# Will this change to a Trainium2 kernel pass its check?

The kernel runs 3 model parts in a row (granite350, mixerl, yuan) on the 8 cores of one Trainium2 chip. It is written with Tile and Bass and kept as a source tree under src/, which a build step joins into one file. The check builds it, runs it in the instruction-level simulator with the race detector on, and compares the outputs with a reference. The source before the change passes.

## The change

~~~diff
--- a/src/common/arena.py
+++ b/src/common/arena.py
@@ -2,7 +2,7 @@
 from src.common.isa import BANK, BF, F32, P
 CONSTS = {
     "ident": ((128,), BF), "mask": ((128,), BF), "mask_t": ((2, 128), BF), "ones": ((128,), F32), "neg": ((128,), F32),
-    "onesb": ((128,), BF), "negb": ((128,), BF), "half": ((8,), F32), "rows": ((128,), BF), "cols": ((36,), F32),
+    "onesb": ((128,), BF), "negb": ((128,), BF), "half": ((8,), F32), "rows": ((128,), BF), "cols": ((60,), F32),
 }
 GRANITE_W = {"g_wo": ((8, 128), BF), "g_wgu": ((8, 512), BF), "g_wd": ((2, 1024), BF)}
 MIXER_W = {"m_wtu": ((3, 512), BF), "m_wtd": ((4, 384), BF), "m_wup": ((8, 512), BF), "m_wdn": ((4, 1024), BF), "m_vec": ((5, 128), BF)}
@@ -17,7 +17,7 @@
     "g_nm": ((2,), BF), "g_p": ((8, 2, 128), BF), "g_rs": ((2,), F32), "g_mixn": ((128,), BF),
 }
 GRANITE_FFN = {
-    "g_xs": ((8, 128), BF), "g_mix": ((8, 128), BF), "g_mixg": ((3, 8, 128), BF), "g_x1n": ((8, 128), F32), "g_x1b": ((128,), BF),
+    "g_xs": ((8, 128), BF), "g_mix": ((8, 128), BF), "g_mixg": ((3, 8, 128), BF), "g_x1n": ((8, 128), F32), "g_x1b": ((2, 128), BF),
     "g_junk1": ((8, 128), BF), "g_x1": ((8, 65), F32), "g_x1g": ((3, 8, 65), F32), "g_hr": ((8,), F32), "g_cc": ((8,), F32),
     "g_th": ((256,), F32), "g_tmp": ((256,), F32), "g_hid": ((256,), BF), "g_hidt": ((2, 128), BF),
 }
--- a/src/common/columns.py
+++ b/src/common/columns.py
@@ -1,13 +1,15 @@
 from src.common.isa import BF
-ROWS = {"g_a": 0, "g_m": 8, "b_tu": 9, "b_td": 13, "b_up": 16, "y_g": 20}
-COUNT = 36
-def turn(k, bank, at):
+ROWS = {"g_a": 0, "g_m": 32, "b_tu": 33, "b_td": 37, "b_up": 40, "y_g": 44}
+GROUPS = [(0, 8), (32, 60)]
+COUNT = 60
+def turn(k, g, bank, at):
     nc, m = k.nc, k.t
     pe, act, dve, pool = at
-    turned = bank[:].bitcast(BF)[:, 0:COUNT]
-    nc.tensor.transpose(turned, m.rows[0:COUNT, :], m.ident[0:COUNT, 0:COUNT]).then_inc(k.pe, 1)
+    a, b = GROUPS[g]
+    turned = bank[:].bitcast(BF)[:, 0 : b - a]
+    nc.tensor.transpose(turned, m.rows[a:b, :], m.ident[a:b, a:b]).then_inc(k.pe, 1)
     nc.vector.wait_ge(k.pe, pe + 1)
-    nc.vector.tensor_copy(m.cols[:], turned).then_inc(k.dve, 1)
+    nc.vector.tensor_copy(m.cols[:, a:b], turned).then_inc(k.dve, 1)
     return pe + 1, act, dve + 1, pool
 def col(k, name, i=0):
     return k.t.cols[:, ROWS[name] + i : ROWS[name] + i + 1]
--- a/src/common/parts.py
+++ b/src/common/parts.py
@@ -1,6 +1,7 @@
 from src.common import exchange, pe as group
 from src.common.isa import P
 SLOTS, PIECES = 3, 15
+GRANITE, MIXER, YUAN = (0, 1, 2, 3, 4, 8, 9, 10), (5, 6, 7), (11, 12, 13, 14)
 def spread(k, q, at, banks, left):
     nc, s = k.nc, q % SLOTS
     pe, act, dve, pool = at
--- a/src/granite350/ffn.py
+++ b/src/granite350/ffn.py
@@ -44,7 +44,7 @@
     for half, b in enumerate(banks):
         nc.tensor.wait_ge(*left["bank", b])
         group.product(nc, k.banks[b][:], [(m.g_hidt[:, j], m.g_wd[:, j, half * 512 : half * 512 + 512]) for j in range(2)]).then_inc(k.pe, 1)
-    at = parts.spread(k, t, (pe + 2, act, dve, pool), banks, left)
+    at = parts.spread(k, parts.GRANITE[t], (pe + 2, act, dve, pool), banks, left)
     if t + SLOTS < TILES:
         nc.gpsimd.wait_ge(*left["x1 read", t])
         exchange.credit(k, k.x1_ok[s])
--- a/src/granite350/finish.py
+++ b/src/granite350/finish.py
@@ -4,13 +4,13 @@
 from src.granite350.config import RESIDUAL
 def add(k, t, at, left):
     nc, m = k.nc, k.t
-    pe, act, dve, pool = parts.collect(k, t, at, GATE[0], left)
+    pe, act, dve, pool = parts.collect(k, parts.GRANITE[t], at, GATE[0], left)
     nc.vector.wait_ge(k.pe, pe)
     nc.vector.scalar_tensor_tensor(out=m.g_y[:, t], in0=k.banks[GATE[0]][:, 0:P], scalar=RESIDUAL, in1=m.g_x1n[:, t], op0=A.mult, op1=A.add).then_inc(k.dve, 1)
     left["y0", t] = left["bank", GATE[0]] = (k.dve, dve + 1)
     nc.gpsimd.wait_ge(k.dve, dve + 1)
     to, slot, landed = (m.g_yall0, t, k.y0_in[0]) if t < 3 else (m.g_yall1, t - 3, k.y0_in[1])
     exchange.gather(k, to[:, slot], m.g_y[:, t], landed)
-    parts.release(k, t, left)
+    parts.release(k, parts.GRANITE[t], left)
     return pe, act, dve + 1, pool
 
--- a/src/granite350/output.py
+++ b/src/granite350/output.py
@@ -25,7 +25,7 @@
     nc.vector.wait_ge(k.pe, pe + 1)
     nc.vector.scalar_tensor_tensor(out=m.g_x1n[:, t], in0=b, scalar=RESIDUAL, in1=m.g_xs[:, t], op0=A.mult, op1=A.add).then_inc(k.dve, 1)
     nc.vector.wait_ge(k.dve, dve + 1)
-    nc.vector.tensor_copy(m.g_x1b[:], m.g_x1n[:, t]).then_inc(k.dve, 1)
+    nc.vector.tensor_copy(m.g_x1b[:, t % 2], m.g_x1n[:, t]).then_inc(k.dve, 1)
     nc.scalar.wait_ge(k.dve, dve + 1)
     stat = m.g_x1[:, t, 64:65]
     nc.scalar.activation(out=m.g_junk1[:, t], in_=m.g_x1n[:, t], func=F.Square, scale=2.0**-4, accum_out=stat).then_inc(k.act, 1)
@@ -38,7 +38,8 @@
     b = k.banks[GATE[1]][:].bitcast(BF)[:, 0:P]
     nc.tensor.wait_ge(*left["x1", t])
     nc.tensor.wait_ge(*left["bank", GATE[1]])
-    group.turn(nc, b, [m.g_x1b[:]], m.ident).then_inc(k.pe, 1)
+    group.turn(nc, b, [m.g_x1b[:, t % 2]], m.ident).then_inc(k.pe, 1)
+    nc.scalar.wait_ge(*left["columns"])
     nc.scalar.wait_ge(k.pe, pe + 1)
     nc.scalar.activation(out=m.g_x1[:, t, 0:64].bitcast(BF), in_=b, func=F.Copy, scale=columns.col(k, "g_m")).then_inc(k.act, 1)
     left["bank", GATE[1]] = (k.act, act + 1)
--- a/src/granite350/plan.py
+++ b/src/granite350/plan.py
@@ -7,8 +7,9 @@
     "granite350_w_gate": (None, ALL), "granite350_w_up": (None, ALL), "granite350_w_down": (ALL, None), "granite350_g_m": (ALL,),
 }
 FIRST = 0
-LOAD = {"xs": 1, "rows": 2, "wqkv": 3, "rows of others": 7, "cs": 9, "wo": 15, "wgu": 18, "wd": 22}
+LOAD = {"xs": 1, "rows": 2, "wqkv": 3, "cs": 9, "wo": 15, "wgu": 18, "wd": 22}
 X = [0, 6, 8, 16, 17, 20, 21, 23]
+ROWS_OF_OTHERS = [7, 11, 12, 13, 14]
 STATS = [(0, 3), (3, 8)]
 COUNT = 24
 def loads(k):
--- a/src/granite350/prepare.py
+++ b/src/granite350/prepare.py
@@ -2,14 +2,14 @@
 from src.common.arena import PEAKS
 from src.common.isa import A
 from src.common.stream import RING
-from src.granite350.plan import LOAD
+from src.granite350.plan import LOAD, ROWS_OF_OTHERS
 def fold(k, at, left):
     nc, m = k.nc, k.t
     nc.tensor.wait_ge(*left["ident"])
-    for n in (2, 7, 11, 12, 13, 14):
-        nc.tensor.wait_ge(k.ring[n % RING], 16 * (n // RING + 1))
-    pe, act, dve, pool = columns.turn(k, k.banks[PEAKS], at)
-    left["columns"] = left["bank", PEAKS] = (k.dve, dve)
+    n = LOAD["rows"]
+    nc.tensor.wait_ge(k.ring[n % RING], 16 * (n // RING + 1))
+    pe, act, dve, pool = columns.turn(k, 0, k.banks[PEAKS], at)
+    left["bank", PEAKS] = (k.dve, dve)
     for n in range(LOAD["wqkv"], LOAD["wqkv"] + 3):
         nc.vector.wait_ge(k.ring[n % RING], 16 * (n // RING + 1))
     nc.vector.wait_ge(k.dve, dve)
@@ -17,4 +17,12 @@
         nc.vector.tensor_scalar(out=m.g_wqkv[:, c], in0=m.g_wqkv[:, c], scalar1=columns.col(k, "g_a", c), scalar2=None, op0=A.mult).then_inc(k.dve, 1)
     left["w_qkv"] = (k.dve, dve + 8)
     return pe, act, dve + 8, pool
+def others(k, at, left):
+    nc = k.nc
+    for n in ROWS_OF_OTHERS:
+        nc.tensor.wait_ge(k.ring[n % RING], 16 * (n // RING + 1))
+    nc.tensor.wait_ge(*left["bank", PEAKS])
+    at = columns.turn(k, 1, k.banks[PEAKS], at)
+    left["columns"] = left["bank", PEAKS] = (k.dve, at[2])
+    return at
 
--- a/src/mixerl/channels.py
+++ b/src/mixerl/channels.py
@@ -2,7 +2,7 @@
 from src.common.arena import HIDDEN, MIXED_UP
 from src.common.isa import A, BF, F, P
 from src.common.stream import RING
-from src.mixerl.config import FIRST_PIECE, TILES
+from src.mixerl.config import TILES
 from src.mixerl.plan import LOAD
 def hand_out(k, at, left):
     nc, m = k.nc, k.t
@@ -54,5 +54,5 @@
                 nc.tensor.wait_ge(*left["hid", j])
             mm = nc.tensor.matmul(k.banks[b][:], lhsT=m.m_hid[:, j, i * P : i * P + P], rhs=m.m_wdn[:, j, half * 512 : half * 512 + 512], start=j == 0, stop=j == 3)
         mm.then_inc(k.pe, 1)
-    return parts.spread(k, FIRST_PIECE + i, (pe + 2, act, dve, pool), banks, left)
+    return parts.spread(k, parts.MIXER[i], (pe + 2, act, dve, pool), banks, left)
 
--- a/src/mixerl/config.py
+++ b/src/mixerl/config.py
@@ -1,4 +1,3 @@
 TOKENS, TILES = 384, 3
 EPS = 1e-6
-FIRST_PIECE = 8
 
--- a/src/mixerl/finish.py
+++ b/src/mixerl/finish.py
@@ -1,11 +1,10 @@
 from src.common import exchange, parts, pe as group
 from src.common.arena import HIDDEN, MIXED_UP
 from src.common.isa import A, BF, F, P
-from src.mixerl.config import FIRST_PIECE
 def add(k, i, at, left):
     nc, m = k.nc, k.t
     bank = MIXED_UP[i % 2]
-    pe, act, dve, pool = parts.collect(k, FIRST_PIECE + i, at, bank, left)
+    pe, act, dve, pool = parts.collect(k, parts.MIXER[i], at, bank, left)
     nc.vector.wait_ge(*left["x2 + b"])
     nc.vector.wait_ge(k.pe, pe)
     nc.vector.tensor_tensor(out=m.m_y[:, i], in0=k.banks[bank][:, 0:P], in1=m.m_x2[:, i], op=A.add).then_inc(k.dve, 1)
@@ -14,7 +13,7 @@
 def send(k, i, at, left):
     k.nc.gpsimd.wait_ge(*left["y1", i])
     exchange.gather(k, k.t.m_yall[:, i], k.t.m_y[:, i], k.y1_in)
-    parts.release(k, FIRST_PIECE + i, left)
+    parts.release(k, parts.MIXER[i], left)
     return at
 def hand_over(k, i, at, left):
     nc, m = k.nc, k.t
--- /dev/null
+++ b/src/order.py
@@ -0,0 +1,23 @@
+ORDER = [
+    ("consts",), ("turn", 0), ("prepare",), ("squares", 0), ("scales", 0), ("turn", 1), ("project", 0), ("others",), ("squares", 1), ("project", 1),
+    ("split", 0), ("peak", 0, 0), ("split", 1), ("turn", 2), ("scales", 1), ("row", 0), ("turn", 3), ("peak", 1, 0), ("project", 2), ("weights", 0),
+    ("norm", 0), ("row", 1), ("split", 2), ("project", 3), ("mix", 0), ("peak", 2, 0), ("send", 0), ("weights", 1), ("norm", 1), ("split", 3),
+    ("peak", 2, 1), ("turn", 4), ("mix", 1), ("turn", 5), ("send", 1), ("row", 2), ("resid", 0), ("project", 4), ("rturn", 0), ("peak", 3, 0),
+    ("weights", 2), ("norm", 2), ("peak", 3, 1), ("resid", 1), ("project", 5), ("row", 3), ("rturn", 1), ("mix", 2), ("split", 4), ("gate", 0),
+    ("turn", 6), ("peak", 4, 0), ("weights", 3), ("peak", 4, 1), ("norm", 3), ("hturn", 0), ("send", 2), ("split", 5), ("peak", 4, 2), ("resid", 2),
+    ("down", 0), ("peak", 4, 3), ("rturn", 2), ("mix", 3), ("row", 4), ("gate", 1), ("peak", 5, 0), ("fold", 0), ("project", 6), ("hturn", 1),
+    ("peak", 5, 1), ("weights", 4), ("split", 6), ("norm", 4), ("peak", 5, 2), ("down", 1), ("peak", 5, 3), ("mix", 4), ("turn", 7), ("row", 5),
+    ("gate", 2), ("peak", 6, 0), ("project", 7), ("fold", 1), ("send", 3), ("hturn", 2), ("peak", 6, 1), ("send", 4), ("weights", 5), ("add", 1),
+    ("peak", 6, 2), ("down", 2), ("peak", 6, 3), ("split", 7), ("row", 6), ("norm", 5), ("add", 0), ("peak", 7, 0), ("resid", 3), ("mix", 5),
+    ("peak", 7, 1), ("resid", 4), ("rturn", 3), ("peak", 7, 2), ("mstat", 0, 1), ("add", 2), ("peak", 7, 3), ("mstat", 0, 0), ("mstat", 0, 2),
+    ("send", 5), ("weights", 6), ("row", 7), ("norm", 6), ("gate", 3), ("mcenter", 0), ("mix", 6), ("mscale", 0), ("weights", 7), ("send", 6),
+    ("rturn", 4), ("hturn", 3), ("mup",), ("norm", 7), ("mix", 7), ("resid", 5), ("down", 3), ("mdn", 0), ("mdn", 1), ("mstat", 1, 0), ("mdn", 2),
+    ("send", 7), ("mstat", 1, 1), ("mstat", 1, 2), ("gate", 4), ("hturn", 4), ("mcenter", 1), ("add", 3), ("mscale", 1), ("rturn", 5), ("resid", 6),
+    ("mout",), ("resid", 7), ("down", 4), ("gate", 5), ("rturn", 6), ("hturn", 5), ("fold", 2), ("rturn", 7), ("add", 4), ("fold", 3), ("fold", 4),
+    ("mcup", 2), ("mcup", 3), ("fold", 5), ("mcup", 0), ("mcup", 1), ("mcdn", 0), ("mcdn", 1), ("gate", 6), ("mbias",), ("madd", 0), ("fold", 6),
+    ("msend", 0), ("down", 5), ("madd", 1), ("mhand", 0), ("hturn", 6), ("mcdn", 2), ("msend", 1), ("down", 6), ("mhand", 1), ("gate", 7),
+    ("hturn", 7), ("madd", 2), ("msend", 2), ("down", 7), ("add", 6), ("add", 5), ("fold", 7), ("add", 7), ("yscale", 0), ("ygate", 0, 0),
+    ("ygate", 0, 1), ("yhid", 0, 0), ("yhid", 0, 1), ("yscale", 1), ("ygate", 1, 1), ("yturn", 0), ("ygate", 1, 0), ("yhid", 1, 1), ("yhid", 1, 0),
+    ("ydn", 0, 0), ("yturn", 1), ("ydn", 0, 1), ("ydn", 1, 0), ("yadd", 0, 0), ("ydn", 1, 1), ("yadd", 0, 1), ("yadd", 1, 0), ("yadd", 1, 1),
+]
+
--- a/src/schedule.py
+++ b/src/schedule.py
@@ -1,9 +1,10 @@
-from src.common import consts, exchange, stream
+from src import order
+from src.common import consts, stream
 from src.granite350 import attend, ffn, finish as granite_finish, front, output, plan as granite_plan, prepare, scales
 from src.mixerl import channels, finish as mixer_finish, norm, plan as mixer_plan, tokens
 from src.yuan import down, fold, gate, plan as yuan_plan
 STEPS = {
-    "consts": consts.emit, "prepare": prepare.fold, "squares": scales.squares, "scales": scales.scales, "turn": front.turn, "project": front.project, "split": front.split,
+    "consts": consts.emit, "prepare": prepare.fold, "others": prepare.others, "squares": scales.squares, "scales": scales.scales, "turn": front.turn, "project": front.project, "split": front.split,
     "peak": attend.peak, "row": attend.row, "weights": attend.weights, "norm": attend.norm, "mix": attend.mix, "send": output.send_mix,
     "resid": output.residual, "rturn": output.turn, "gate": ffn.gate, "hturn": ffn.turn, "down": ffn.down, "add": granite_finish.add,
     "mstat": norm.stats, "mcenter": norm.center, "mscale": norm.scale, "mup": tokens.up, "mdn": tokens.down,
@@ -11,28 +12,6 @@
     "mhand": mixer_finish.hand_over, "msend": mixer_finish.send,
     "fold": fold.fold, "yscale": gate.scales, "ygate": gate.gate, "yhid": gate.hidden, "yturn": gate.turn, "ydn": down.down, "yadd": down.add,
 }
-def front_of(t):
-    return [("project", t), ("split", t), *[("peak", t, j) for j in range(len(attend.jobs(t)))], ("row", t), ("weights", t), ("norm", t), ("mix", t), ("send", t)]
-ORDER = [("consts",), ("squares", 0), ("turn", 0), ("prepare",), ("squares", 1), ("scales", 0), ("turn", 1), ("scales", 1)]
-for _t in range(8):
-    ORDER += [*front_of(_t), ("fold", _t)]
-    if _t < 6:
-        ORDER += [("turn", _t + 2)]
-    if _t > 1:
-        ORDER += [("resid", _t - 2), ("rturn", _t - 2)]
-    if _t > 3:
-        ORDER += [("gate", _t - 4), ("hturn", _t - 4), ("down", _t - 4)]
-    if _t > 4:
-        ORDER += [("add", _t - 5)]
-ORDER += [("mstat", 0, 0), ("mstat", 0, 1), ("mstat", 0, 2), ("mcenter", 0), ("mscale", 0), ("mup",), ("mdn", 0), ("mdn", 1), ("mdn", 2)]
-ORDER += [("mstat", 1, 0), ("mstat", 1, 1), ("mstat", 1, 2), ("mcenter", 1), ("mscale", 1), ("mout",), ("mbias",)]
-ORDER += [("resid", 6), ("rturn", 6), ("gate", 4), ("hturn", 4), ("down", 4), ("mcup", 0), ("resid", 7), ("rturn", 7), ("add", 3)]
-for _t in range(5, 8):
-    ORDER += [("gate", _t), ("hturn", _t), ("down", _t), ("mcup", _t - 4), ("add", _t - 1)]
-ORDER += [("add", 7), ("mcdn", 0), ("mcdn", 1), ("mcdn", 2)]
-ORDER += [("madd", 0), ("mhand", 0), ("madd", 1), ("mhand", 1), ("msend", 0), ("msend", 1), ("madd", 2), ("msend", 2)]
-ORDER += [("yscale", 0), ("yscale", 1), ("ygate", 0, 0), ("yhid", 0, 0), ("ygate", 0, 1), ("yhid", 0, 1), ("ygate", 1, 0), ("yhid", 1, 0), ("yturn", 0)]
-ORDER += [("ygate", 1, 1), ("yhid", 1, 1), ("ydn", 0, 0), ("ydn", 0, 1), ("yturn", 1), ("yadd", 0, 0), ("ydn", 1, 0), ("yadd", 0, 1), ("ydn", 1, 1), ("yadd", 1, 0), ("yadd", 1, 1)]
 def run(k):
     stream.issue(k, granite_plan.loads(k), granite_plan.FIRST)
     stream.issue(k, mixer_plan.loads(k), mixer_plan.FIRST)
@@ -40,7 +19,7 @@
     left["yuan loads"] = yuan_plan.loads(k)
     stream.issue(k, left["yuan loads"][0:8], yuan_plan.FIRST)
     at = (0, 0, 0, 0)
-    for what, *args in ORDER:
+    for what, *args in order.ORDER:
         at = STEPS[what](k, *args, at, left)
     return at
 
--- a/src/yuan/config.py
+++ b/src/yuan/config.py
@@ -2,5 +2,4 @@
 EPS = 1e-6
 HIDDEN = 688
 BLOCKS = [(j * 128, min(128, 688 - j * 128)) for j in range(6)]
-FIRST_PIECE = 11
 
--- a/src/yuan/down.py
+++ b/src/yuan/down.py
@@ -1,7 +1,7 @@
 from src.common import exchange, parts, pe as group
 from src.common.isa import A, P
 from src.common.stream import RING
-from src.yuan.config import BLOCKS, FIRST_PIECE
+from src.yuan.config import BLOCKS
 from src.yuan.plan import LOAD
 def down(k, i, h, at, left):
     nc, m = k.nc, k.t
@@ -14,10 +14,10 @@
         cols = slice(h * 1024 + q * 512, h * 1024 + q * 512 + 512)
         nc.tensor.wait_ge(*left["bank", b])
         group.product(nc, k.banks[b][:], [(m.y_hidt[0:n, i, j], m.y_wd[0:n, j, cols]) for j, (_, n) in enumerate(BLOCKS)]).then_inc(k.pe, 1)
-    return parts.spread(k, FIRST_PIECE + 2 * i + h, (pe + 2, act, dve, pool), banks, left)
+    return parts.spread(k, parts.YUAN[2 * i + h], (pe + 2, act, dve, pool), banks, left)
 def add(k, i, h, at, left):
     nc, m = k.nc, k.t
-    q, bank = FIRST_PIECE + 2 * i + h, 4 * i + 1 + h
+    q, bank = parts.YUAN[2 * i + h], 4 * i + 1 + h
     pe, act, dve, pool = parts.collect(k, q, at, bank, left)
     nc.vector.wait_ge(k.pe, pe)
     nc.vector.tensor_tensor(out=m.y_y[:, i, h], in0=k.banks[bank][:, 0:P], in1=m.m_y[:, i], op=A.add).then_inc(k.dve, 1)
~~~

## Review

The diff renumbers the pieces handed to parts.spread, parts.collect and parts.release (new tuples GRANITE, MIXER, YUAN) and replaces the order of all steps. Starting from that hunk in src/common/parts.py: which slots, semaphores and counts depend on the piece number q?

~~~text
$ cat -n src/common/parts.py | sed -n '1,60p'
1	from src.common import exchange, pe as group
2	from src.common.isa import P
3	SLOTS, PIECES = 3, 15
4	def spread(k, q, at, banks, left):
5	    nc, s = k.nc, q % SLOTS
6	    pe, act, dve, pool = at
7	    if q >= SLOTS:
8	        nc.vector.wait_ge(k.parts_ok[s], exchange.CREDIT * (q // SLOTS))
9	        nc.scalar.wait_ge(k.parts_ok[s], exchange.CREDIT * (q // SLOTS))
10	    nc.vector.wait_ge(k.pe, pe - 1)
11	    nc.vector.tensor_copy(k.t.part[:, s, 0:512], k.banks[banks[0]][:]).then_inc(k.dve, 1)
12	    nc.scalar.wait_ge(k.pe, pe)
13	    nc.scalar.copy(k.t.part[:, s, 512:1024], k.banks[banks[1]][:]).then_inc(k.act, 1)
14	    left["bank", banks[0]], left["bank", banks[1]] = (k.dve, dve + 1), (k.act, act + 1)
15	    nc.gpsimd.wait_ge(k.dve, dve + 1)
16	    nc.gpsimd.wait_ge(k.act, act + 1)
17	    exchange.scatter(k, k.t.parts[:, s], k.t.part[:, s], k.parts_in[s])
18	    return pe, act + 1, dve + 1, pool
19	def collect(k, q, at, bank, left):
20	    nc, s = k.nc, q % SLOTS
21	    nc.tensor.wait_ge(k.parts_in[s], exchange.PIECE * (q // SLOTS + 1))
22	    nc.tensor.wait_ge(*left["bank", bank])
23	    group.total(nc, k.banks[bank][:, 0:P], k.t.parts[:, s], k.t.ident).then_inc(k.pe, 1)
24	    left["parts read", q] = (k.pe, at[0] + 1)
25	    return at[0] + 1, at[1], at[2], at[3]
26	def release(k, q, left):
27	    if q + SLOTS < PIECES:
28	        k.nc.gpsimd.wait_ge(*left["parts read", q])
29	        exchange.credit(k, k.parts_ok[q % SLOTS])
~~~

parts.py lines 5 to 9 and 27 to 29 show that piece q shares slot q % 3 and waits for the credits of piece q-3. By the new order each release precedes the piece three later. Hazards to follow: slot credits, single tiles rewritten early, cols rows, memory overlap, banks, arrival counts. In the Yuan steps that the new order interleaves (yscale, ygate, yhid, yturn), which waits guard tiles and banks?

~~~text
$ cat -n src/yuan/gate.py | sed -n '1,75p'
1	from src.common import exchange, pe as group, rms, swiglu
2	from src.common.isa import BF, P
3	from src.yuan.config import BLOCKS, EPS, HIDDEN
4	HALF = HIDDEN // 2
5	def scales(k, i, at, left):
6	    m = k.t
7	    sums = m.y_g[:, :, P + i : P + i + 1].rearrange("p r o -> p (r o)")
8	    at = rms.gate_scales(k, at, sums, m.y_hr[:, i : i + 1], m.y_cc[:, i : i + 1], EPS, (k.yt_in, exchange.PIECE))
9	    left["y scales", i] = at[3]
10	    return at
11	def gate(k, i, h, at, left):
12	    nc, m = k.nc, k.t
13	    pe, act, dve, pool = at
14	    x = [m.y_g[:, r, 64 * i : 64 * i + 64].bitcast(BF) for r in range(8)]
15	    nc.tensor.wait_ge(k.fold, 16)
16	    nc.tensor.wait_ge(k.yt_in, exchange.PIECE)
17	    for b, c in ((4 * i + h, h * HALF), (4 * i + 2 + h, HIDDEN + h * HALF)):
18	        nc.tensor.wait_ge(*left["bank", b])
19	        group.product(nc, k.banks[b][:, 0:HALF], [(x[r], m.y_w[:, r, c : c + HALF]) for r in range(8)]).then_inc(k.pe, 1)
20	    left["gates", i, h] = pe
21	    return pe + 2, act, dve, pool
22	def hidden(k, i, h, at, left):
23	    m, cols, pe = k.t, slice(h * HALF, h * HALF + HALF), left["gates", i, h]
24	    b = [k.banks[4 * i + 2 * j + h][:, 0:HALF] for j in range(2)]
25	    scaled = left["y scales", i]
26	    at = swiglu.activate(k, at, b[0], b[1], m.y_hr[:, i : i + 1], m.y_cc[:, i : i + 1], m.y_th[:, i, cols], m.y_tmp[:, i, cols], m.y_hid[:, i, cols], (scaled, scaled, pe + 1, pe + 2))
27	    left["bank", 4 * i + h] = left["bank", 4 * i + 2 + h] = left["y hidden", i, h] = (k.dve, at[2])
28	    return at
29	def turn(k, i, at, left):
30	    nc, m = k.nc, k.t
31	    pe, act, dve, pool = at
32	    b = k.banks[4 * i][:].bitcast(BF)
33	    nc.tensor.wait_ge(*left["y hidden", i, 1])
34	    group.turn(nc, b, [m.y_hid[:, i, a : a + n] for a, n in BLOCKS], m.ident).then_inc(k.pe, 1)
35	    nc.scalar.wait_ge(k.pe, pe + 1)
36	    nc.scalar.copy(m.y_hidt[:, i, 0:5].rearrange("p j n -> p (j n)"), b[:, 0:640]).then_inc(k.act, 1)
37	    nc.scalar.copy(m.y_hidt[0:48, i, 5], b[0:48, 640:768]).then_inc(k.act, 1)
38	    left["y turned", i] = left["bank", 4 * i] = (k.act, act + 2)
39	    return pe + 1, act + 2, dve, pool
~~~

On the tensor engine, yturn waits only for left["y hidden", i, 1] (gate.py line 33), while it reads both halves of y_hid and overwrites bank 4*i (lines 32 to 34). The new order runs yhid 1 1 before yhid 1 0 and has ydn 0 0 between them and yturn 1, so the wait may no longer cover half 0. Which banks does ydn 0 0, from the diff's hunk in src/yuan/down.py, wait for on the tensor engine?

~~~text
$ cat -n src/yuan/down.py | sed -n '1,45p'
1	from src.common import exchange, parts, pe as group
2	from src.common.isa import A, P
3	from src.common.stream import RING
4	from src.yuan.config import BLOCKS, FIRST_PIECE
5	from src.yuan.plan import LOAD
6	def down(k, i, h, at, left):
7	    nc, m = k.nc, k.t
8	    pe, act, dve, pool = at
9	    banks = (4 * i + 1, 4 * i + 2) if h == 0 else (4 * i + 3, 4 * i)
10	    for n in range(LOAD["wd"], LOAD["wd"] + 6):
11	        nc.tensor.wait_ge(k.ring[n % RING], 16 * (n // RING + 1))
12	    nc.tensor.wait_ge(*left["y turned", i])
13	    for q, b in enumerate(banks):
14	        cols = slice(h * 1024 + q * 512, h * 1024 + q * 512 + 512)
15	        nc.tensor.wait_ge(*left["bank", b])
16	        group.product(nc, k.banks[b][:], [(m.y_hidt[0:n, i, j], m.y_wd[0:n, j, cols]) for j, (_, n) in enumerate(BLOCKS)]).then_inc(k.pe, 1)
17	    return parts.spread(k, FIRST_PIECE + 2 * i + h, (pe + 2, act, dve, pool), banks, left)
18	def add(k, i, h, at, left):
19	    nc, m = k.nc, k.t
20	    q, bank = FIRST_PIECE + 2 * i + h, 4 * i + 1 + h
21	    pe, act, dve, pool = parts.collect(k, q, at, bank, left)
22	    nc.vector.wait_ge(k.pe, pe)
23	    nc.vector.tensor_tensor(out=m.y_y[:, i, h], in0=k.banks[bank][:, 0:P], in1=m.m_y[:, i], op=A.add).then_inc(k.dve, 1)
24	    left["bank", bank] = (k.dve, dve + 1)
25	    nc.gpsimd.wait_ge(k.dve, dve + 1)
26	    exchange.gather(k, (m.y_yall0, m.y_yall1)[i][:, h], m.y_y[:, i, h], k.y2_in[i])
27	    parts.release(k, q, left)
28	    return pe, act, dve + 1, pool
~~~

down.py lines 9 to 15 show that ydn 0 0 waits for left["y turned", 0] and banks 1 and 2, last set (gate.py line 27) by yhid 0 1 and yhid 0 0; neither reaches yhid 1 0. gate.py line 26 calls swiglu.activate. Which engine writes y_hid and reads the banks there, and does anything in it hold the tensor engine?

~~~text
$ cat -n src/common/swiglu.py | sed -n '1,50p'
1	from src.common.isa import A, F
2	def activate(k, at, g, u, half_r, scale, th, tmp, out, ready):
3	    nc = k.nc
4	    pe, act, dve, pool = at
5	    nc.scalar.wait_ge(k.pool, ready[0])
6	    nc.scalar.wait_ge(k.pe, ready[2])
7	    nc.scalar.activation(out=th, in_=g, func=F.Tanh, scale=half_r).then_inc(k.act, 1)
8	    nc.vector.wait_ge(k.act, act + 1)
9	    nc.vector.scalar_tensor_tensor(out=tmp, in0=th, scalar=1.0, in1=g, op0=A.add, op1=A.mult).then_inc(k.dve, 1)
10	    nc.vector.wait_ge(k.pool, ready[1])
11	    nc.vector.wait_ge(k.pe, ready[3])
12	    nc.vector.wait_ge(k.dve, dve + 1)
13	    nc.vector.scalar_tensor_tensor(out=out, in0=u, scalar=scale, in1=tmp, op0=A.mult, op1=A.mult).then_inc(k.dve, 1)
14	    return pe, act + 1, dve + 2, pool
~~~

swiglu.py lines 5 to 13 wait and compute on the scalar and vector engines; none of them holds the tensor engine. gate.py line 34 and down.py line 16 use the module src/common/pe.py under the name group. Does group.turn or group.product carry a wait of its own that could order yturn 1 after yhid 1 0?

~~~text
$ cat -n src/common/pe.py | sed -n '1,50p'
1	def product(nc, out, pairs):
2	    for i, (lhs, rhs) in enumerate(pairs):
3	        last = nc.tensor.matmul(out, lhsT=lhs, rhs=rhs, start=i == 0, stop=i == len(pairs) - 1)
4	    return last
5	def turn(nc, out, blocks, ident):
6	    at = 0
7	    for b in blocks:
8	        rows, cols = b.shape
9	        last = nc.tensor.transpose(out[0:cols, at : at + rows], b, ident[0:rows, 0:rows])
10	        at += rows
11	    return last
12	def total(nc, out, parts, ident):
13	    return product(nc, out, [(ident[:], parts[:, r]) for r in range(8)])
~~~

swiglu.py lines 9 and 13 put the last bank read and the y_hid write on the vector engine, and pe.py lines 1 to 13 show no wait in group.turn or group.product. Nothing read so far orders yturn 1 after yhid 1 0. The diff also grows cols and g_x1b in src/common/arena.py; where are they placed, and does the growth overlap a neighbour?

~~~text
$ cat -n src/common/arena.py | sed -n '1,80p'
1	from types import SimpleNamespace
2	from src.common.isa import BANK, BF, F32, P
3	CONSTS = {
4	    "ident": ((128,), BF), "mask": ((128,), BF), "mask_t": ((2, 128), BF), "ones": ((128,), F32), "neg": ((128,), F32),
5	    "onesb": ((128,), BF), "negb": ((128,), BF), "half": ((8,), F32), "rows": ((128,), BF), "cols": ((36,), F32),
6	}
7	GRANITE_W = {"g_wo": ((8, 128), BF), "g_wgu": ((8, 512), BF), "g_wd": ((2, 1024), BF)}
8	MIXER_W = {"m_wtu": ((3, 512), BF), "m_wtd": ((4, 384), BF), "m_wup": ((8, 512), BF), "m_wdn": ((4, 1024), BF), "m_vec": ((5, 128), BF)}
9	YUAN_W = {"y_w": ((8, 1376), BF), "y_wd": ((6, 2048), BF), "y_stage": ((2, 1376), BF), "y_fold": ((2, 688), F32)}
10	KEPT = {
11	    "m_bs": ((2, 3, 6), F32), "m_bg": ((2, 3, 8, 6), F32), "g_yall0": ((3, 8, 128), BF), "g_yall1": ((5, 8, 128), BF),
12	    "g_y": ((8, 128), BF), "m_y": ((3, 128), BF), "part": ((3, 1024), BF), "parts": ((3, 8, 128), BF),
13	}
14	GRANITE_FRONT = {
15	    "g_x": ((8, 1024), BF), "g_wqkv": ((8, 256), BF), "g_cs": ((8, 2, 32), BF),     "g_rstd": ((8,), F32), "g_junk": ((8, 128), BF), "g_xt": ((2, 8, 128), BF), "g_ss": ((8,), F32), "g_ssg0": ((8, 3), F32), "g_ssg1": ((8, 5), F32), "g_csr": ((2, 32), F32), "g_t1": ((3, 2, 32), F32), "g_t2": ((3, 2, 32), F32),
16	    "g_qk": ((2, 192), BF), "g_q": ((8, 2, 128), BF), "g_k": ((1024,), BF), "g_v": ((8, 66), BF), "g_nmx": ((2, 2), F32),
17	    "g_nm": ((2,), BF), "g_p": ((8, 2, 128), BF), "g_rs": ((2,), F32), "g_mixn": ((128,), BF),
18	}
19	GRANITE_FFN = {
20	    "g_xs": ((8, 128), BF), "g_mix": ((8, 128), BF), "g_mixg": ((3, 8, 128), BF), "g_x1n": ((8, 128), F32), "g_x1b": ((128,), BF),
21	    "g_junk1": ((8, 128), BF), "g_x1": ((8, 65), F32), "g_x1g": ((3, 8, 65), F32), "g_hr": ((8,), F32), "g_cc": ((8,), F32),
22	    "g_th": ((256,), F32), "g_tmp": ((256,), F32), "g_hid": ((256,), BF), "g_hidt": ((2, 128), BF),
23	}
24	MIXER = {
25	    "m_mv": ((3, 2), F32), "m_rs": ((3,), F32), "m_h": ((3, 128), F32), "m_hb": ((3, 128), BF),
26	    "m_u": ((4, 128), BF), "m_x2": ((3, 128), F32), "m_h2t": ((384,), BF), "m_h2g": ((8, 384), BF), "m_hid": ((4, 384), BF),
27	    "m_yall": ((3, 8, 128), BF), "m_junk": ((2, 128), BF), "y_t": ((130,), F32), "y_g": ((8, 130), F32),
28	}
29	YUAN = {
30	    "y_hr": ((2,), F32), "y_cc": ((2,), F32), "y_th": ((2, 688), F32), "y_tmp": ((2, 688), F32), "y_hid": ((2, 688), BF),
31	    "y_hidt": ((2, 6, 128), BF), "y_y": ((2, 2, 128), BF), "y_yall0": ((2, 8, 128), BF), "y_yall1": ((2, 8, 128), BF),
32	}
33	LAYOUT = [
34	    ("consts", CONSTS, None), ("granite_w", GRANITE_W, None), ("mixer_w", MIXER_W, None), ("yuan_w", YUAN_W, None), ("kept", KEPT, None),
35	    ("front", GRANITE_FRONT, None), ("ffn", GRANITE_FFN, None), ("mixer", MIXER, "front"), ("yuan", YUAN, "ffn"),
36	]
37	SIZE = {BF: 2, F32: 4}
38	FRONT, PEAKS, WEIGHTS, MIXED, GATE = (0, 1), 2, (3, 4), 5, (6, 7)
39	HIDDEN, MIXED_UP = (0, 1, 2, 3), (4, 5)
40	def bytes_of(shape, dtype):
41	    n = SIZE[dtype]
42	    for d in shape:
43	        n *= d
44	    return (n + 31) // 32 * 32
45	def offsets():
46	    base, end, out = {}, 0, {}
47	    for region, tensors, on in LAYOUT:
48	        at = base[region] = end if on is None else base[on]
49	        for name, (shape, dtype) in tensors.items():
50	            out[name] = at
51	            at += bytes_of(shape, dtype)
52	        end = max(end, at)
53	    return out, end
54	def slab_of(nc):
55	    return nc.sbuf_tensor("slab", [P, offsets()[1] // 4], F32)
56	def open_slab(nc):
57	    table, size = offsets()
58	    start = nc.sbuf_base - size
59	    assert start % 32 == 0
60	    return SimpleNamespace(
61	        **{name: nc.alloc_sbuf_tensor_at(name, [P, *shape], dtype, offset=start + table[name])
62	           for _, tensors, _ in LAYOUT for name, (shape, dtype) in tensors.items()})
63	def open_banks(nc):
64	    return [nc.alloc_psum_tensor(f"bank{i}", [P, BANK], F32) for i in range(8)]
~~~

arena.py lines 45 to 53 place tensors in a running sum, so both grown tiles push later tiles up and overlap no new neighbour; growth is 96 bytes for cols and 256 for g_x1b. The region mixer lies on front and yuan on ffn (line 35). Which waits on semaphores other than the four engine counters exist, whose increments the new order in the diff could place after the wait?

~~~text
$ grep -rnE 'wait_ge\(k\.(ring|fold|[a-z0-9]+_(in|ok))|exchange\.(gather|credit|scatter)|k\.fold|, \(?k\.[a-z0-9]+_in' src
src/main.py:15:            for sem, pieces in ((k.y0_in[0], 3), (k.y0_in[1], 5), (k.y1_in, 3), (k.y2_in[0], 2), (k.y2_in[1], 2)):
src/common/parts.py:8:        nc.vector.wait_ge(k.parts_ok[s], exchange.CREDIT * (q // SLOTS))
src/common/parts.py:9:        nc.scalar.wait_ge(k.parts_ok[s], exchange.CREDIT * (q // SLOTS))
src/common/parts.py:17:    exchange.scatter(k, k.t.parts[:, s], k.t.part[:, s], k.parts_in[s])
src/common/parts.py:21:    nc.tensor.wait_ge(k.parts_in[s], exchange.PIECE * (q // SLOTS + 1))
src/common/parts.py:29:        exchange.credit(k, k.parts_ok[q % SLOTS])
src/common/kit.py:14:    k.y0_in, k.y2_in = ([nc.alloc_semaphore(f"{n}{i}") for i in range(2)] for n in ("y0_in", "y2_in"))
src/common/kit.py:16:    k.y1_in, k.h2_in, k.yt_in = (nc.alloc_semaphore(n) for n in ("y1_in", "h2_in", "yt_in"))
src/common/kit.py:17:    k.fold, k.end = nc.alloc_semaphore("fold"), nc.alloc_semaphore("end")
src/common/stream.py:5:            k.nc.sync.wait_ge(k.ring[n % RING], 16 * (n // RING))
src/granite350/output.py:11:        nc.gpsimd.wait_ge(k.mix_ok[s], exchange.CREDIT * (t // SLOTS))
src/granite350/output.py:12:    exchange.gather(k, m.g_mixg[:, s], m.g_mix[:, t], k.mix_in[s])
src/granite350/output.py:19:    nc.tensor.wait_ge(k.ring[n % RING], 16 * (n // RING + 1))
src/granite350/output.py:20:    nc.tensor.wait_ge(k.mix_in[s], exchange.PIECE * (t // SLOTS + 1))
src/granite350/output.py:24:    nc.vector.wait_ge(k.ring[n % RING], 16 * (n // RING + 1))
src/granite350/output.py:47:        nc.gpsimd.wait_ge(k.x1_ok[s], exchange.CREDIT * (t // SLOTS))
src/granite350/output.py:48:    exchange.gather(k, m.g_x1g[:, s], m.g_x1[:, t], k.x1_in[s])
src/granite350/output.py:51:        exchange.credit(k, k.mix_ok[s])
src/granite350/front.py:12:    nc.tensor.wait_ge(k.ring[n % RING], 16 * (n // RING + 1))
src/granite350/front.py:36:            nc.vector.wait_ge(k.ring[n % RING], 16 * (n // RING + 1))
src/granite350/finish.py:12:    to, slot, landed = (m.g_yall0, t, k.y0_in[0]) if t < 3 else (m.g_yall1, t - 3, k.y0_in[1])
src/granite350/finish.py:13:    exchange.gather(k, to[:, slot], m.g_y[:, t], landed)
src/granite350/ffn.py:16:        nc.tensor.wait_ge(k.ring[n % RING], 16 * (n // RING + 1))
src/granite350/ffn.py:41:    nc.tensor.wait_ge(k.ring[n % RING], 16 * (n // RING + 1))
src/granite350/ffn.py:50:        exchange.credit(k, k.x1_ok[s])
src/granite350/prepare.py:10:        nc.tensor.wait_ge(k.ring[n % RING], 16 * (n // RING + 1))
src/granite350/prepare.py:14:        nc.vector.wait_ge(k.ring[n % RING], 16 * (n // RING + 1))
src/granite350/scales.py:10:    nc.scalar.wait_ge(k.ring[n % RING], 16 * (n // RING + 1))
src/granite350/scales.py:15:    exchange.gather(k, to[:], m.g_ss[:, a:b], k.ss_in[g])
src/granite350/scales.py:20:    at = rms.scale(k, at, sums, m.g_rstd[:, a:b], EPS, (k.ss_in[g], exchange.PIECE))
src/mixerl/tokens.py:11:    nc.tensor.wait_ge(k.ring[n % RING], 16 * (n // RING + 1))
src/mixerl/tokens.py:31:    nc.tensor.wait_ge(k.ring[n % RING], 16 * (n // RING + 1))
src/mixerl/norm.py:15:        exchange.gather(k, m.m_bg[:, n], m.m_bs[:, n], k.stat_in[n], "R p i s -> S p i R s")
src/mixerl/norm.py:20:    nc.vector.wait_ge(k.stat_in[n], exchange.PIECE)
src/mixerl/norm.py:26:    nc.vector.wait_ge(k.ring[j % RING], 16 * (j // RING + 1))
src/mixerl/norm.py:36:    nc.vector.wait_ge(k.ring[j % RING], 16 * (j // RING + 1))
src/mixerl/channels.py:21:    exchange.gather(k, m.m_h2g[:], m.m_h2t[:], k.h2_in)
src/mixerl/channels.py:26:    nc.vector.wait_ge(k.ring[n % RING], 16 * (n // RING + 1))
src/mixerl/channels.py:36:    nc.tensor.wait_ge(k.ring[n % RING], 16 * (n // RING + 1))
src/mixerl/channels.py:37:    nc.tensor.wait_ge(k.h2_in, exchange.PIECE)
(53 lines in all)
~~~

The 40 printed of 53 matches end at src/mixerl/channels.py line 37; the other 13 are not shown. output.py lines 11 and 47 wait for slot credits that lines 51 and ffn.py line 50 give; the diff has rturn t-3 before send t for t 3 to 7 and down t-3 before rturn t. gate.py line 15 waits for k.fold; the matches show no increment of it. Where does the fold step named in the order increment it, and could it also order yturn 1?

~~~text
$ cat -n src/yuan/fold.py | sed -n '1,60p'
1	from src.common import columns, stream
2	from src.common.isa import A, F
3	from src.common.stream import RING
4	from src.yuan.config import HIDDEN
5	from src.yuan.plan import LOAD
6	def fold(k, c, at, left):
7	    nc, m = k.nc, k.t
8	    pe, act, dve, pool = at
9	    nc.scalar.wait_ge(*left["columns"])
10	    nc.vector.wait_ge(*left["columns"])
11	    for i in range(2):
12	        cols, n = slice(i * HIDDEN, i * HIDDEN + HIDDEN), LOAD["w"] + 4 * c + i
13	        nc.scalar.wait_ge(k.ring[n % RING], 16 * (n // RING + 1))
14	        if c > 0:
15	            nc.scalar.wait_ge(k.fold, 2 * c - 1 + i)
16	        nc.scalar.activation(out=m.y_fold[:, i], in_=m.y_w[:, c, cols], func=F.Copy, scale=columns.col(k, "y_g", c)).then_inc(k.act, 1)
17	        n += 2
18	        nc.vector.wait_ge(k.ring[n % RING], 16 * (n // RING + 1))
19	        nc.vector.wait_ge(k.act, act + 1 + i)
20	        nc.vector.scalar_tensor_tensor(out=m.y_w[:, c, cols], in0=m.y_stage[:, c % 2, cols], scalar=columns.col(k, "y_g", 8 + c), in1=m.y_fold[:, i], op0=A.mult, op1=A.add).then_inc(k.fold, 1)
21	    if c < 6:
22	        nc.sync.wait_ge(k.fold, 2 * c + 2)
23	        stream.issue(k, left["yuan loads"][4 * c + 8 : 4 * c + 12], LOAD["w"] + 4 * c + 8)
24	    if c == 5:
25	        stream.issue(k, left["yuan loads"][32:], LOAD["wd"])
26	    return pe, act + 2, dve, pool
~~~

The diff's order also moves peak, row, weights, norm and mix of neighbouring tiles past each other. Which waits in src/granite350/attend.py guard the shared tiles g_nmx and g_nm and the banks PEAKS, WEIGHTS and MIXED?

~~~text
$ cat -n src/granite350/attend.py | sed -n '1,80p'
1	from src.common import pe as group
2	from src.common.arena import MIXED, PEAKS, WEIGHTS
3	from src.common.isa import A, BF, F, P, X
4	from src.granite350.config import SCALE
5	def jobs(t):
6	    n = (t + 1) * P
7	    return [(0, 2, 0, n)] if t < 2 else [(h, h + 1, a, min(a + 512, n)) for h in range(2) for a in range(0, n, 512)]
8	def peak(k, t, j, at, left):
9	    nc, m = k.nc, k.t
10	    pe, act, dve, pool = at
11	    bank = k.banks[PEAKS]
12	    h0, h1, a, b = jobs(t)[j]
13	    w = b - a
14	    nc.tensor.wait_ge(*left["qk", t])
15	    nc.tensor.wait_ge(*left["bank", PEAKS])
16	    for h in range(h0, h1):
17	        s = bank[:, (h - h0) * w : (h - h0) * w + w]
18	        mm = nc.tensor.matmul(s, lhsT=m.g_q[0:64, t, h], rhs=m.g_k[0:64, a:b], start=True, stop=b <= t * P)
19	        if b > t * P:
20	            mm = nc.tensor.matmul(s[:, w - P : w], lhsT=m.ident[:], rhs=m.mask[:], start=False, stop=True)
21	    mm.then_inc(k.pe, 1)
22	    to = m.g_nm[:, h0:h1] if t < 4 else m.g_nmx[:, h0, a // 512 : a // 512 + 1]
23	    nc.vector.wait_ge(k.pe, pe + 1)
24	    nc.vector.tensor_reduce(out=to, in_=bank[:, 0 : (h1 - h0) * w].rearrange("p (h n) -> p h n", n=w), axis=X, op=A.max, negate=True).then_inc(k.dve, 1)
25	    dve += 1
26	    if t >= 4 and j == 3:
27	        nc.vector.wait_ge(k.dve, dve)
28	        nc.vector.tensor_tensor(out=m.g_nm[:], in0=m.g_nmx[:, :, 0], in1=m.g_nmx[:, :, 1], op=A.min).then_inc(k.dve, 1)
29	        dve += 1
30	    left["bank", PEAKS] = (k.dve, dve)
31	    return pe + 1, act, dve, pool
32	def row(k, t, at, left):
33	    nc, m = k.nc, k.t
34	    pe, act, dve, pool = at
35	    bank = k.banks[PEAKS]
36	    nc.tensor.wait_ge(*left["bank", PEAKS])
37	    for h in range(2):
38	        mm = nc.tensor.matmul(bank[64:65, h * P : h * P + P], lhsT=m.g_nm[:, h : h + 1], rhs=m.ident[:], start=True, stop=True)
39	    mm.then_inc(k.pe, 1)
40	    nc.scalar.wait_ge(k.pe, pe + 1)
41	    nc.scalar.copy(m.g_q[64:65, t].rearrange("p h n -> p (h n)"), bank[64:65, 0:256]).then_inc(k.act, 1)
42	    left["row", t] = left["bank", PEAKS] = (k.act, act + 1)
43	    return pe + 1, act + 1, dve, pool
44	def weights(k, t, at, left):
45	    nc, m = k.nc, k.t
46	    pe, act, dve, pool = at
47	    pv = k.banks[MIXED]
48	    pairs = (t + 2) // 2
49	    nc.tensor.wait_ge(*left["row", t])
50	    for p in range(pairs + 1):
51	        if p < pairs:
52	            keys = range(2 * p, min(2 * p + 2, t + 1))
53	            s = k.banks[WEIGHTS[p % 2]]
54	            nc.tensor.wait_ge(*left["bank", WEIGHTS[p % 2]])
55	            for j in keys:
56	                c = (j % 2) * 256
57	                mm = nc.tensor.matmul(s[:, c : c + 256], lhsT=m.g_k[0:65, j * P : j * P + P], rhs=m.g_q[0:65, t].rearrange("p h n -> p (h n)"), start=True, stop=j < t)
58	                if j == t:
59	                    mm = nc.tensor.matmul(s[:, c : c + 256], lhsT=m.ident[:], rhs=m.mask_t[:].rearrange("p h n -> p (h n)"), start=False, stop=True)
60	            mm.then_inc(k.pe, 1)
61	            nc.scalar.wait_ge(k.pe, pe + 1 + p)
62	            nc.scalar.activation(out=m.g_p[:, keys[0] : keys[-1] + 1].rearrange("p j h n -> p (j h n)"), in_=s[:, 0 : len(keys) * 256], func=F.Exp, scale=SCALE).then_inc(k.act, 1)
63	            left["bank", WEIGHTS[p % 2]] = (k.act, act + 1 + p)
64	        if p > 0:
65	            if p == 1:
66	                nc.tensor.wait_ge(*left["v", t])
67	                nc.tensor.wait_ge(*left["bank", MIXED])
68	            nc.tensor.wait_ge(k.act, act + p)
69	            for j in range(2 * p - 2, min(2 * p, t + 1)):
70	                for h in range(2):
71	                    mm = nc.tensor.matmul(pv[:, h * 128 : h * 128 + 65], lhsT=m.g_p[:, j, h], rhs=m.g_v[:, j, 0:65], start=j + h == 0, stop=(j, h) == (t, 1))
72	    mm.then_inc(k.pe, 1)
73	    left["mixed", t] = (k.pe, pe + pairs + 1)
74	    return pe + pairs + 1, act + pairs, dve, pool
75	def norm(k, t, at, left):
76	    nc, m = k.nc, k.t
77	    pe, act, dve, pool = at
78	    both = k.banks[MIXED][:, 0:256].rearrange("p (h n) -> p h n", h=2)
79	    nc.vector.wait_ge(*left["mixed", t])
80	    nc.vector.reciprocal(m.g_rs[:], both[:, :, 64:65].rearrange("p h o -> p (h o)")).then_inc(k.dve, 1)
~~~

The diff double-buffers g_x1b and moves gate, hturn and down; g_hid, g_th and g_tmp stay single in arena.py line 22. Which waits in src/granite350/ffn.py guard g_hid, g_hidt and the GATE banks 6 and 7?

~~~text
$ cat -n src/granite350/ffn.py | sed -n '1,60p'
1	from src.common import exchange, parts, pe as group, rms, swiglu
2	from src.common.arena import GATE
3	from src.common.isa import BF, P
4	from src.common.stream import RING
5	from src.granite350.config import EPS, HIDDEN, SLOTS, TILES
6	from src.granite350.plan import LOAD
7	def gate(k, t, at, left):
8	    nc, m, s = k.nc, k.t, t % SLOTS
9	    pe = at[0]
10	    g, u = (k.banks[b][:, 0:HIDDEN] for b in GATE)
11	    landed = (k.x1_in[s], exchange.PIECE * (t // SLOTS + 1))
12	    half_r, scale = m.g_hr[:, t : t + 1], m.g_cc[:, t : t + 1]
13	    at = rms.gate_scales(k, at, m.g_x1g[:, s, :, 64:65].rearrange("p r o -> p (r o)"), half_r, scale, EPS, landed)
14	    x = [m.g_x1g[:, s, r, 0:64].bitcast(BF) for r in range(8)]
15	    for n in (LOAD["wgu"], LOAD["wgu"] + 1):
16	        nc.tensor.wait_ge(k.ring[n % RING], 16 * (n // RING + 1))
17	    nc.tensor.wait_ge(*landed)
18	    for b, bank, c in ((g, GATE[0], 0), (u, GATE[1], HIDDEN)):
19	        nc.tensor.wait_ge(*left["bank", bank])
20	        group.product(nc, b, [(x[r], m.g_wgu[:, r, c : c + HIDDEN]) for r in range(8)]).then_inc(k.pe, 1)
21	    at = swiglu.activate(k, (pe + 2, *at[1:]), g, u, half_r, scale, m.g_th[:], m.g_tmp[:], m.g_hid[:], (at[3] - 1, at[3], pe + 1, pe + 2))
22	    left["hidden", t] = (k.dve, at[2])
23	    left["bank", GATE[0]] = left["bank", GATE[1]] = (k.dve, at[2])
24	    left["x1 read", t] = (k.pe, pe + 2)
25	    return at
26	def turn(k, t, at, left):
27	    nc, m = k.nc, k.t
28	    pe, act, dve, pool = at
29	    b = k.banks[GATE[0]][:].bitcast(BF)[:, 0:HIDDEN]
30	    nc.tensor.wait_ge(*left["hidden", t])
31	    nc.tensor.wait_ge(*left["bank", GATE[0]])
32	    group.turn(nc, b, [m.g_hid[:, j * P : j * P + P] for j in range(2)], m.ident).then_inc(k.pe, 1)
33	    nc.scalar.wait_ge(k.pe, pe + 1)
34	    nc.scalar.copy(m.g_hidt[:].rearrange("p j n -> p (j n)"), b).then_inc(k.act, 1)
35	    left["turned", t] = left["bank", GATE[0]] = (k.act, act + 1)
36	    return pe + 1, act + 1, dve, pool
37	def down(k, t, at, left):
38	    nc, m, s = k.nc, k.t, t % SLOTS
39	    pe, act, dve, pool = at
40	    n = LOAD["wd"]
41	    nc.tensor.wait_ge(k.ring[n % RING], 16 * (n // RING + 1))
42	    nc.tensor.wait_ge(*left["turned", t])
43	    banks = GATE[1], GATE[0]
44	    for half, b in enumerate(banks):
45	        nc.tensor.wait_ge(*left["bank", b])
46	        group.product(nc, k.banks[b][:], [(m.g_hidt[:, j], m.g_wd[:, j, half * 512 : half * 512 + 512]) for j in range(2)]).then_inc(k.pe, 1)
47	    at = parts.spread(k, t, (pe + 2, act, dve, pool), banks, left)
48	    if t + SLOTS < TILES:
49	        nc.gpsimd.wait_ge(*left["x1 read", t])
50	        exchange.credit(k, k.x1_ok[s])
51	    return at
~~~

fold.py lines 12 to 25 raise k.fold on the vector engine, and the order has folds 0 to 7 ascending before ygate; the tensor engine meets that count at gate.py line 15 only before each ygate product, so yturn 1 stays unordered. attend.py and ffn.py guard banks by left; g_nm has no reader wait there beyond bank PEAKS. Do loads and readers of rows and columns follow ROWS with its new gap from 8 to 32?

~~~text
$ grep -rnE 'ROWS|m\.rows|left\["columns"\]|columns\.|y hidden' src
src/common/columns.py:2:ROWS = {"g_a": 0, "g_m": 8, "b_tu": 9, "b_td": 13, "b_up": 16, "y_g": 20}
src/common/columns.py:8:    nc.tensor.transpose(turned, m.rows[0:COUNT, :], m.ident[0:COUNT, 0:COUNT]).then_inc(k.pe, 1)
src/common/columns.py:13:    return k.t.cols[:, ROWS[name] + i : ROWS[name] + i + 1]
src/granite350/output.py:43:    nc.scalar.activation(out=m.g_x1[:, t, 0:64].bitcast(BF), in_=b, func=F.Copy, scale=columns.col(k, "g_m")).then_inc(k.act, 1)
src/granite350/plan.py:2:from src.common.columns import ROWS
src/granite350/plan.py:22:        return m.rows[ROWS[to] : ROWS[to] + src.shape[0], :], src
src/granite350/prepare.py:11:    pe, act, dve, pool = columns.turn(k, k.banks[PEAKS], at)
src/granite350/prepare.py:12:    left["columns"] = left["bank", PEAKS] = (k.dve, dve)
src/granite350/prepare.py:17:        nc.vector.tensor_scalar(out=m.g_wqkv[:, c], in0=m.g_wqkv[:, c], scalar1=columns.col(k, "g_a", c), scalar2=None, op0=A.mult).then_inc(k.dve, 1)
src/mixerl/tokens.py:22:        nc.scalar.activation(out=m.m_u[:, j], in_=k.banks[b][:, 0:P], func=F.Gelu_apprx_tanh, bias=columns.col(k, "b_tu", j)).then_inc(k.act, 1)
src/mixerl/tokens.py:37:    nc.vector.scalar_tensor_tensor(out=m.m_x2[:, i], in0=b, scalar=columns.col(k, "b_td", i), in1=m.g_y[:, i], op0=A.add, op1=A.add).then_inc(k.dve, 1)
src/mixerl/channels.py:41:    nc.scalar.activation(out=m.m_hid[:, j], in_=b, func=F.Gelu_apprx_tanh, bias=columns.col(k, "b_up", j)).then_inc(k.act, 1)
src/yuan/gate.py:27:    left["bank", 4 * i + h] = left["bank", 4 * i + 2 + h] = left["y hidden", i, h] = (k.dve, at[2])
src/yuan/gate.py:33:    nc.tensor.wait_ge(*left["y hidden", i, 1])
src/yuan/fold.py:9:    nc.scalar.wait_ge(*left["columns"])
src/yuan/fold.py:10:    nc.vector.wait_ge(*left["columns"])
src/yuan/fold.py:16:        nc.scalar.activation(out=m.y_fold[:, i], in_=m.y_w[:, c, cols], func=F.Copy, scale=columns.col(k, "y_g", c)).then_inc(k.act, 1)
src/yuan/fold.py:20:        nc.vector.scalar_tensor_tensor(out=m.y_w[:, c, cols], in0=m.y_stage[:, c % 2, cols], scalar=columns.col(k, "y_g", 8 + c), in1=m.y_fold[:, i], op0=A.mult, op1=A.add).then_inc(k.fold, 1)
~~~

The last result shows rows loaded through ROWS (plan.py line 22) and columns read through col, so the gap is consistent. It also shows left["y hidden", i, h] set at gate.py line 27 and read at line 33 only, for h = 1. Does the check report the unordered access of yturn 1 to yhid 1 0's output and bank 4?

## Verdict

1. The change reorders the steps, splits the columns turn, renumbers pieces and doubles g_x1b.
2. yturn 1 on the tensor engine reads both halves of y_hid[:, 1] and writes bank 4 (gate.py 32 to 34); its single wait is left["y hidden", 1, 1]. Before, yhid 1 0 preceded yhid 1 1 on the vector engine, so that count covered half 0.
3. Now yhid 1 1 precedes yhid 1 0. The vector engine reads bank 4 and writes half 0 (swiglu.py 9 and 13) after the awaited count. Between them and yturn 1 stands ydn 0 0, whose tensor waits are the wd loads, yturn 0 and banks 1 and 2 (down.py 9 to 15); none reaches yhid 1 0. pe.py 1 to 11 adds no wait. This should fire on y_hid half 0 and on bank 4.
4. Piece slots: parts.py 7 to 9 and 27 to 29; each release precedes the piece three later in the new order. Closed.
5. Slots of g_mixg and g_x1g: output.py 11, 47, 51 and ffn.py 48 to 50; credits precede waits. Closed.
6. Peak and row: the PEAKS bank chain in attend.py 15, 30, 36 and 42 also protects g_nm. Closed.
7. Placement is a running sum within each region, and mixer and yuan lie on front and ffn (arena.py 45 to 53). The SBUF limit, the remaining mixer steps and the g_x1b readers beyond the diff were not read: open, weighed as unlikely.
8. Step 3 weighs most: data race.

Forecast: data race.

## The check

~~~text
tile_stack_granite350_mixerl_yuan.py: 34 modules, 997 lines
E   concourse.bass_interp.WorkerRaceCondition: Worker process crashed during simulation: 1 (exit code 1), 2 (exit code 1), 3 (exit code 1), 4 (exit code 1), 5 (exit code 1), 6 (exit code 1), 7 (exit code 1), 8 (exit code 1)
E   Worker 1 raised bass_rust.RaceCondition: Single-core race (core 0)
E   READ(timed_kernel/y_hid_176) without proper synchronization with prior op WRITE(timed_kernel/y_hid_176) which is DVE instruction #262, but this READ is only synchronized with DVE instructions through #260.
E   Prior Instruction I-2622 : DVE TensorScalarPtr wait:S[dve]>=245 out=[dt.bfloat16@timed_kernel/y_hid_176_set+688:[[1376, 128], [1, 344]]] in=[dt.float32@bank6_set:[[512, 128], [1, 344]], dt.float32@timed_kernel/y_cc_173_set+1:[[2, 128], [1, 1]], dt.float32@timed_kernel/y_tmp_175_set+688:[[1376, 128], [1, 344]]] op0=AluOpType.mult reverse0=False op1=AluOpType.mult reverse1=False apply_transpose=False is_tensor_scalar_addr=False is_scalar_tensor_tensor=True is_tensor_tensor_scan=False negate_second_output=False  update:S[dve]++1 layer=timed_kernel
E   Current Instruction I-2654 :  PE Matmult wait:S[dve]>=244 out=[dt.bfloat16@bank4_set:[[1024, 128], [1, 128]]] in=[dt.bfloat16@timed_kernel/ident_94_set:[[128, 128], [1, 128]], dt.bfloat16@timed_kernel/y_hid_176_set+688:[[1376, 128], [1, 128]]] start_tensor_calc=True stop_tensor_calc=True is_transpose=True tile_size=(128, 128) tile_position=(0, 0)  layer=timed_kernel
E   Prior WRITE AP: PhysicalAccessPattern(ap=[[1376, 128], [1, 344]], offset=688, dtype=dt.bfloat16, dynamic_ap_info=None, memref='timed_kernel/y_hid_176', memsetref='timed_kernel/y_hid_176_set', shape_register=None, bass_ap=None)
E   Current READ AP: PhysicalAccessPattern(ap=[[1376, 128], [1, 128]], offset=688, dtype=dt.bfloat16, dynamic_ap_info=None, memref='timed_kernel/y_hid_176', memsetref='timed_kernel/y_hid_176_set', shape_register=None, bass_ap=None)
E   Shadow view of prior WRITE:1070
E   Shadow view of current READ:1078
E   Prior Instruction Traceback:
E     File "test_sim_stack_granite350_mixerl_yuan.py", line 1161, in test_tile_stack_granite350_mixerl_yuan
E       _rtest()
E     File "test_sim_stack_granite350_mixerl_yuan.py", line 867, in test_tile_stack_granite350_mixerl_yuan
E       _ret = tile_stack_granite350_mixerl_yuan_kernel(tc, ins, outs)
E     File "src/main.py:14, in tile_stack_granite350_mixerl_yuan_kernel
E       schedule__run(k)
E     File "src/schedule.py:23, in schedule__run
E       at = schedule__STEPS[what](k, *args, at, left)
E     File "src/yuan/gate.py:26, in yuan_gate__hidden
E       at = common_swiglu__activate(k, at, b[0], b[1], m.y_hr[:, i : i + 1], m.y_cc[:, i : i + 1], m.y_th[:, i, cols], m.y_tmp[:, i, cols], m.y_hid[:, i, cols], (scaled, scaled, pe + 1, pe + 2))
E     File "src/common/swiglu.py:13, in common_swiglu__activate
E       nc.vector.scalar_tensor_tensor(out=out, in0=u, scalar=scale, in1=tmp, op0=common_isa__A.mult, op1=common_isa__A.mult).then_inc(k.dve, 1)
E   Current Instruction Traceback:
E     File "test_sim_stack_granite350_mixerl_yuan.py", line 1161, in test_tile_stack_granite350_mixerl_yuan
E       _rtest()
E     File "test_sim_stack_granite350_mixerl_yuan.py", line 867, in test_tile_stack_granite350_mixerl_yuan
E       _ret = tile_stack_granite350_mixerl_yuan_kernel(tc, ins, outs)
E     File "src/main.py:14, in tile_stack_granite350_mixerl_yuan_kernel
E       schedule__run(k)
E     File "src/schedule.py:23, in schedule__run
E       at = schedule__STEPS[what](k, *args, at, left)
E     File "src/yuan/gate.py:34, in yuan_gate__turn
E       common_pe__turn(nc, b, [m.y_hid[:, i, a : a + n] for a, n in yuan_config__BLOCKS], m.ident).then_inc(k.pe, 1)
E     File "src/common/pe.py:9, in common_pe__turn
E       last = nc.tensor.transpose(out[0:cols, at : at + rows], b, ident[0:rows, 0:rows])
E   caused by RuntimeError: in instruction I-2654: OpDebugInfo(OpDebugInfoData { op_name: None, tensorizer_id: None, filename: Some("tile_stack_granite350_mixerl_yuan.py"), lineno: Some(146), bass_funcname: Some("common_pe__turn"), kernel_name: Some("test_tile_stack_granite350_mixerl_yuan:timed_kernel"), 
E   (The other workers' errors are in this exception's `raised`, and on stderr.)
1 failed
~~~

## Finding the cause

The check reported the race: the transpose of gate.py line 34 reads y_hid after a wait for vector count 244, and the prior write is the store of half 0 of row 1. Does a wait for both halves in the Yuan turn cure it, and does anything later in the changed kernel then fail?

The message names a tensor-engine read of y_hid at offset 688, row 1 half 0, in the transpose of gate.py line 34. It waits for vector count 244, while the prior write, swiglu.py line 13 from gate.py line 26, first waits itself for count 245 and so completes beyond 244. Line 33 of gate.py waits only for left["y hidden", i, 1]. In the old order yhid 1 0 came before yhid 1 1, so that count covered both halves. The new ORDER in src/order.py puts ("yhid", 1, 1) before ("yhid", 1, 0), and ydn 0 0, the one step between ("yhid", 1, 0) and ("yturn", 1), adds no tensor wait that reaches yhid 1 0. Bank 4, read by yhid 1 0, is overwritten by the same transpose without its wait.

~~~diff
--- a/src/yuan/gate.py
+++ b/src/yuan/gate.py
@@ -30,6 +30,7 @@
     nc, m = k.nc, k.t
     pe, act, dve, pool = at
     b = k.banks[4 * i][:].bitcast(BF)
+    nc.tensor.wait_ge(*left["y hidden", i, 0])
     nc.tensor.wait_ge(*left["y hidden", i, 1])
     group.turn(nc, b, [m.y_hid[:, i, a : a + n] for a, n in BLOCKS], m.ident).then_inc(k.pe, 1)
     nc.scalar.wait_ge(k.pe, pe + 1)
~~~

With both halves awaited, the transpose follows the store of half 0 and the last vector read of bank 4, so the reported race should disappear. The order of steps is kept, the added wait looks back to an earlier step and cannot block, and the check likely passes.

~~~text
tile_stack_granite350_mixerl_yuan.py: 34 modules, 998 lines
Relative error of output 0 in the simulator: 1.575e-03
Relative error of output 1 in the simulator: 3.305e-03
Relative error of output 2 in the simulator: 4.399e-03
1 passed
~~~

## Why

The new list in src/order.py puts ("yhid", 1, 1) before ("yhid", 1, 0), but src/yuan/gate.py line 33 let the transpose of yturn 1 wait only for left["y hidden", 1, 1]. That vector count, 244, did not cover the store of half 0 of y_hid, whose own wait is for 245, and the check raised RaceCondition on y_hid. With a second wait, for left["y hidden", i, 0], the check passed. The transpose also writes bank 4, which yhid 1 0 reads; the printed race is on y_hid and the added wait covers both, so the runs do not isolate the bank. In this kernel, the wait on half 1's count sufficed where half 1 was emitted last; where half 0 was emitted last it failed, and awaiting both counts held.

Read before the verdict: src/common/parts.py:1-60, src/yuan/gate.py:1-75, src/yuan/down.py:1-45, src/common/swiglu.py:1-50, src/common/pe.py:1-50, src/common/arena.py:1-80, src/yuan/fold.py:1-60, src/granite350/attend.py:1-80, src/granite350/ffn.py:1-60.
